# Will this change to a Trainium2 kernel pass its check?

The kernel runs 4 model parts in a row (aimv2, gmlpb, mamba370, rnnt) on the 8 cores of one Trainium2 chip. It is written with Tile and Bass and kept as a source tree under src/, which a build step joins into one file. The check builds it, runs it in the instruction-level simulator with the race detector on, and compares the outputs with a reference. The source before the change passes.

## The change

~~~diff
--- a/src/aimv2/attention.py
+++ b/src/aimv2/attention.py
@@ -9,7 +9,7 @@
 from src.common.pe import Feed, flip_out, warm
 from src.common.lanes import Ring
 from src.common.section import behind, finished, section
-from src.gmlpb.position import permute
+from src.gmlpb.position import pad, permute
 WEIGHTS = (3, 5, 9)
 PIECES = (0, 0, 0, 3, 3, 3, 3, 3, 4, 4)
 def attention(k):
@@ -50,6 +50,9 @@
                 scores.step()
         norm.run(between)
         consts.rest(k)
+        k.pool.hold(nc.gpsimd)
+        padded = pad(k, nc.gpsimd, k.pool, "recv2")
+        k.pool.hold(nc.gpsimd)
         permute(k, range(4, 8))
         feed.add(project(k, 0, 2, norm, k.bank[2], scaled[0]), project(k, 1, 2, norm, k.bank[3], scaled[1]))
         for n in (0, 0, 1, 0, 0, 1) + (0,) * 8:
@@ -85,6 +88,7 @@
         end = attend.place(2)
         finished(k, "send1a", (k.dve, placed))
         finished(k, "send1b", (k.dve, end))
+        finished(k, "recv2", (k.pool, padded))
         finished(k, list(vectors.PLAN), (vector_lane, rows))
         finished(k, ["xo_0", "xo_1", "gm_0", "gm_1"], (own_lane, own))
         behind(k)
--- a/src/aimv2/dense.py
+++ b/src/aimv2/dense.py
@@ -7,7 +7,7 @@
 from src.common.section import finished, section
 from src.gmlpb import dense_in
 from src.gmlpb.loads import constants
-from src.gmlpb.position import Turn
+from src.gmlpb.position import Turn, pad
 from src.mamba370 import weights
 ISSUE = {1: "down01", 2: "win1", 3: "win0", 5: "wout1"}
 def dense(k):
@@ -27,6 +27,7 @@
         def behind(g):
             if g == 0:
                 vectors.turn(k, k.bank[6:8])
+                pad(k, nc.vector, k.dve, "wposT")
             if g in ISSUE:
                 k.stream.issue(ISSUE[g])
             if g == 1:
@@ -64,7 +65,7 @@
         dense_in.gelu_first(k, counts, banks)
         for _ in range(2):
             turned = turn.copy(nc.vector, k.dve)
-        last = warm(k, k.bank[4], 14)
+        last = warm(k, k.bank[4], 18)
         finished(k, ["wposT", "bank0", "bank1"], turned, (k.pe, last))
         finished(k, "bank2", (k.act, done[2]), (k.pe, last))
 
--- a/src/gmlpb/plan.py
+++ b/src/gmlpb/plan.py
@@ -6,7 +6,7 @@
 PLAN = {
     **{f"wpp{i}": (WPP[i], [ABC, CORES, ABC], BF16) for i in range(8)},
     "y1": (W + 15552, [ABC, DIM], BF16),
-    "wposT": (W + 20480, [ABC, CORES, T], BF16),
+    "wposT": (W + 20480, [128, CORES, T], BF16),
     "gs": (W + 41728, [ABC, HALF], BF16),
     "bs": (W + 44800, [ABC, HALF], BF16),
     "brow": (W + 47872, [128, HALF], BF16),
@@ -19,7 +19,7 @@
     "prod": (W + 55968, [ABC, 16, ABC], BF16),
     "gvn": (W + 59040, [ABC, HALF], BF16),
     "uT": (W + 62112, [ABC, 16, ABC], BF16),
-    "recv2": (RECV + 2560, [ABC, CORES, 192], BF16),
+    "recv2": (RECV + 2560, [128, CORES, 192], BF16),
     "recv3_0": (RECV + 5632, [ABC, CORES, ABC], BF16),
     "recv3_1": (RECV + 7168, [ABC, CORES, ABC], BF16),
 }
--- a/src/gmlpb/position.py
+++ b/src/gmlpb/position.py
@@ -1,4 +1,6 @@
 from src.common.dims import A, AB, ABC, BF16
+def pad(k, engine, lane, name):
+    return lane(engine.memset(k[name][ABC:128], 0.0))
 def permute(k, tiles):
     g = k.nc.gpsimd
     for t in tiles:
@@ -26,5 +28,5 @@
         t, ps, count = self.open.pop(0)
         k.pe.hold(engine, count)
         copy = engine.copy if engine is k.nc.scalar else engine.tensor_copy
-        return lane, lane(copy(k["wposT"][:, :, ABC * t:ABC * t + ABC], ps))
+        return lane, lane(copy(k["wposT"][0:ABC, :, ABC * t:ABC * t + ABC], ps))
 
--- a/src/schedule.py
+++ b/src/schedule.py
@@ -2,6 +2,7 @@
 from src.aimv2.attention import attention
 from src.aimv2.dense import dense
 from src.common import exchange, outputs
+from src.common.dims import ABC
 from src.gmlpb import loads as gmlpb_loads
 from src.gmlpb.dense_out import dense_out
 from src.gmlpb.spatial import spatial
@@ -25,7 +26,7 @@
     turn = "R e S t -> S e R t"
     exchange.send(k, (k["recv1a"][:], k["send1a"][:], turn), (k["recv1b"][:], k["send1b"][:], turn))
     dense(k)
-    exchange.send(k, (k["recv2"][:], k["gvn"][:].rearrange("p (s f) -> p s f", s=8), "R t S f -> S t R f"))
+    exchange.send(k, (k["recv2"][0:ABC], k["gvn"][:].rearrange("p (s f) -> p s f", s=8), "R t S f -> S t R f"))
     spatial(k)
     exchange.send(k, *[(k[f"recv3_{q}"][:], k[f"send3_{q}"][:], "R f S t -> S f R t") for q in range(2)])
     dense_out(k)
~~~

## Review

The change pads two tiles, wposT and recv2, to 128 partitions with memsets on Vector and GpSimd and adds one finished record, for recv2. Which lines of src/ name recv2, wposT or pad?

~~~text
$ grep -rnE 'recv2|wposT|\bABC =|gvn|import.*pad|RECV' src
src/aimv2/plan.py:2:from src.common.arena import CONST, EXTRA, RECV
src/aimv2/plan.py:23:    "send1a": (RECV + 14848, [128, 8, ABC], BF16),
src/aimv2/plan.py:28:    "recv1a": (RECV, [128, 8, ABC], BF16),
src/aimv2/plan.py:29:    "recv1b": (RECV + 1536, [128, 8, D], BF16),
src/aimv2/dense.py:56:        finished(k, "gvn", (k.dve, send))
src/aimv2/dense.py:68:        finished(k, ["wposT", "bank0", "bank1"], turned, (k.pe, last))
src/schedule.py:28:    exchange.send(k, (k["recv2"][:], k["gvn"][:].rearrange("p (s f) -> p s f", s=8), "R t S f -> S t R f"))
src/common/arena.py:6:RECV = 6 * KB
src/gmlpb/dense_in.py:44:    v, vn, st = k["gv"], k["gvn"], k["gstats"]
src/gmlpb/plan.py:1:from src.common.arena import EXTRA, RECV
src/gmlpb/plan.py:9:    "wposT": (W + 20480, [ABC, CORES, T], BF16),
src/gmlpb/plan.py:20:    "gvn": (W + 59040, [ABC, HALF], BF16),
src/gmlpb/plan.py:22:    "recv2": (RECV + 2560, [ABC, CORES, 192], BF16),
src/gmlpb/plan.py:23:    "recv3_0": (RECV + 5632, [ABC, CORES, ABC], BF16),
src/gmlpb/plan.py:24:    "recv3_1": (RECV + 7168, [ABC, CORES, ABC], BF16),
src/gmlpb/position.py:29:        return lane, lane(copy(k["wposT"][:, :, ABC * t:ABC * t + ABC], ps))
src/gmlpb/spatial.py:8:        recv, wposT, one = k["recv2"], k["wposT"], k["ones"]
src/gmlpb/spatial.py:15:                    nc.tensor.matmul(ps[0:ABC, 0:384], recv[:, c, TILE * q:TILE * q + TILE], wposT[:, c, 384 * th:384 * th + 384], start=c == 0, stop=False)
src/mamba370/plan.py:1:from src.common.arena import EXTRA, RECV
src/mamba370/plan.py:11:    "recv4": (RECV + 8704, [128, CORES, 4, AB], BF16),
src/mamba370/plan.py:36:    "recv5_0": (RECV + 12800, [128, CORES, AB], BF16),
src/mamba370/plan.py:37:    "recv5_1": (RECV + 13824, [128, CORES, AB], BF16),
~~~

The grep listed recv2 at RECV + 2560, wposT at W + 20480, and a matmul in src/gmlpb/spatial.py line 15 that takes whole partitions of both. What stands around that matmul, and which waits precede it?

~~~text
$ cat -n src/gmlpb/spatial.py | sed -n '1,70p'
1	from src.aimv2.down import first_sums
2	from src.common.dims import ABC
3	from src.common.section import behind, finished, section
4	from src.gmlpb.config import TILE
5	def spatial(k):
6	    nc, pe = k.nc, k.pe
7	    with section(k, "gmlpb_spatial"):
8	        recv, wposT, one = k["recv2"], k["wposT"], k["ones"]
9	        row = slice(64, 65)
10	        copied, started = [], False
11	        for q in range(2):
12	            for th in range(2):
13	                ps = k.bank[2 * q + th]
14	                for c in range(8):
15	                    nc.tensor.matmul(ps[0:ABC, 0:384], recv[:, c, TILE * q:TILE * q + TILE], wposT[:, c, 384 * th:384 * th + 384], start=c == 0, stop=False)
16	                n = pe(nc.tensor.matmul(ps[0:ABC, 0:384], one[row, 0:ABC], k["brow"][row, 384 * th:384 * th + 384], start=False, stop=True))
17	                if not started:
18	                    started = True
19	                    pe.hold(nc.sync, n)
20	                    k.stream.issue("down10")
21	                engine, lane = (nc.vector, k.dve) if th else (nc.scalar, k.act)
22	                pe.hold(engine, n)
23	                copy = engine.tensor_copy if th else engine.copy
24	                copied.append((lane, lane(copy(k[f"send3_{q}"][:, 4 * th:4 * th + 4, :], ps[0:ABC, 0:384].rearrange("p (c t) -> p c t", c=4)))))
25	        for q in range(2):
26	            finished(k, f"send3_{q}", copied[2 * q], copied[2 * q + 1])
27	        for b in range(4):
28	            finished(k, f"bank{b}", (pe, pe.n), copied[b])
29	        behind(k)
30	        first_sums(k, 1, k.bank[7], 0, 8)
~~~

The same grep put the copy into wposT in src/gmlpb/position.py and its finished record at src/aimv2/dense.py line 68. In which order does dense.py issue the callback behind, the turns and the records?

~~~text
$ cat -n src/aimv2/dense.py | sed -n '1,75p'
1	from src.aimv2.down import first_out, first_sums
2	from src.aimv2.gate_up import gate_up
3	from src.aimv2.project import norm, project
4	from src.common import vectors
5	from src.common.dims import ACT, GELU, LN_EXP, SILU
6	from src.common.pe import warm
7	from src.common.section import finished, section
8	from src.gmlpb import dense_in
9	from src.gmlpb.loads import constants
10	from src.gmlpb.position import Turn
11	from src.mamba370 import weights
12	ISSUE = {1: "down01", 2: "win1", 3: "win0", 5: "wout1"}
13	def dense(k):
14	    nc = k.nc
15	    with section(k, "aimv2_dense"):
16	        added, c = project(k)
17	        k.pe.hold(nc.sync, c)
18	        rows = constants(k, k.io[0])
19	        k.stream.issue("wpg")
20	        turn = Turn(k)
21	        turn.tiles(k.bank[4:6])
22	        ready = norm(k, added, c)
23	        k.stream.take(nc.vector)
24	        nc.scalar.preload_act_table_set(SILU)
25	        for _ in range(2):
26	            copied = turn.copy(nc.scalar, k.act)
27	        def behind(g):
28	            if g == 0:
29	                vectors.turn(k, k.bank[6:8])
30	            if g in ISSUE:
31	                k.stream.issue(ISSUE[g])
32	            if g == 1:
33	                weights.halves(k)
34	            if 2 <= g <= 4:
35	                weights.fold(k, g - 2)
36	        ready = gate_up(k, ready, behind)
37	        nc.scalar.preload_act_table_set(LN_EXP)
38	        k.act(nc.scalar.activation(k["hf"][:], k["hdt"][:, 1, :], ACT.Exp))
39	        copied[0].hold(nc.tensor, copied[1])
40	        k.dve.hold(nc.tensor, ready)
41	        halves = [(k.bank[b], slice(256 * i, 256 * i + 256)) for i, b in enumerate((0, 4))]
42	        counts = [first_sums(k, 0, bank, cols=cols) for bank, cols in halves]
43	        turn.tiles([k.bank[b] for b in (5, 7, 3, 6)])
44	        warm(k, k.bank[1], 4)
45	        ready = dense_in.norm_in(k, [lambda i=i, h=h: first_out(k, 0, *h, counts[i]) for i, h in enumerate(halves)], k.bank[4])
46	        nc.scalar.preload_act_table_set(GELU)
47	        for engine, lane in ((nc.scalar, k.act), (nc.scalar, k.act), (nc.vector, k.dve), (nc.vector, k.dve)):
48	            copied = turn.copy(engine, lane)
49	        k.io[0].hold(nc.tensor, rows)
50	        k.io[0].hold(nc.vector, rows)
51	        done = dense_in.second_half(k, ready, k.bank[0:3])
52	        nc.scalar.preload_act_table_set(LN_EXP)
53	        c = dense_in.norm_second(k, done)
54	        ready = dense_in.rstd_second(k, c)
55	        send = dense_in.scale_second(k, ready)
56	        finished(k, "gvn", (k.dve, send))
57	        nc.scalar.preload_act_table_set(GELU)
58	        banks = [k.bank[b] for b in (3, 6, 7, 5)]
59	        copied[0].hold(nc.tensor, copied[1])
60	        k.act.hold(nc.tensor, done[0])
61	        counts = dense_in.first_half(k, banks)
62	        k.act.hold(nc.tensor, done[2])
63	        turn.tiles(k.bank[0:2])
64	        dense_in.gelu_first(k, counts, banks)
65	        for _ in range(2):
66	            turned = turn.copy(nc.vector, k.dve)
67	        last = warm(k, k.bank[4], 14)
68	        finished(k, ["wposT", "bank0", "bank1"], turned, (k.pe, last))
69	        finished(k, "bank2", (k.act, done[2]), (k.pe, last))
~~~

The lines read show the matmul of src/gmlpb/spatial.py line 15 contracting over all partitions of recv2 and wposT, so pads count. Which tiles of this plan overlap RECV + 2560 to RECV + 5632 and W + 20480?

~~~text
$ cat -n src/aimv2/plan.py | sed -n '1,80p'
1	from src.aimv2.config import DIM, T, TILES
2	from src.common.arena import CONST, EXTRA, RECV
3	from src.common.arena import WORK as W
4	from src.common.dims import ABC, BF16, D, F32, OWN
5	XN, PT = 4, 8
6	PLAN = {
7	    "hT": (W, [128, 8, T], BF16),
8	    "wqkv": (W + 20480, [128, 8, 3, 128], BF16),
9	    "qT": (W + 26624, [128, T], BF16),
10	    "kT": (W + 29184, [128, T], BF16),
11	    "v": (W + 31744, [128, 10, 132], BF16),
12	    "garows": (W + 34400, [8, 128], BF16),
13	    "ga": (W + 34400 + 256, [128, 8], F32),
14	    "stats1": (W + 34688, [128, 2, 16], F32),
15	    "junk": (W + 34816, [128, DIM], BF16),
16	    **{f"xn{i}": (W + 36864 + 2048 * i, [128, DIM], BF16) for i in range(XN)},
17	    **{f"xt{i}": (W + 45056 + 2048 * i, [128, DIM], BF16) for i in range(TILES)},
18	    **{f"pT{i}": (W + 38912 + 1024 * i, [128, 512], BF16) for i in range(PT)},
19	    "diag": (W + 47104, [128, 4, 128], BF16),
20	    "nmb0": (W + 48128, [128, 512], BF16),
21	    "nmb1": (W + 49152, [128, 512], BF16),
22	    "mixn": (W + 50176, [128, 4, 128], BF16),
23	    "send1a": (RECV + 14848, [128, 8, ABC], BF16),
24	    "send1b": (EXTRA + 6144, [128, 8, D], BF16),
25	    "mx": (CONST + 5216, [128, 10, 4], F32),
26	    "nm": (CONST + 5376, [128, 10], F32),
27	    "rinv": (CONST + 5440, [128, 12], F32),
28	    "recv1a": (RECV, [128, 8, ABC], BF16),
29	    "recv1b": (RECV + 1536, [128, 8, D], BF16),
30	    "x1_0": (W, [ABC, DIM], F32),
31	    "x1_1": (W + 4096, [128, 512], F32),
32	    "h2_0": (W + 6144, [ABC, DIM], BF16),
33	    "h2_1": (W + 8192, [128, 512], BF16),
34	    "h2T": (W + 9216, [128, 8, OWN], BF16),
35	    "y0_0": (W + 12352, [ABC, DIM], BF16),
36	    "y0_1": (W + 14400, [128, 512], BF16),
37	    "stats2": (W + 15424, [128, 16], F32),
38	    "hid": (W + 32768, [128, 22, OWN], BF16),
39	    "sg0": (W + 39808, [128, 3, OWN], BF16),
40	    "sg1": (W + 40768, [128, 3, OWN], BF16),
41	    "xo_0": (W + 59136, [ABC, DIM], BF16),
42	    "xo_1": (W + 61184, [128, 512], BF16),
43	    "gm_0": (W + 62208, [ABC, DIM], BF16),
44	    "gm_1": (W + 64256, [128, 512], BF16),
45	}
~~~

The plan shows wqkv, qT, kT and v over wposT bytes during attention. No line printed so far shows what orders them. What do section, finished and behind do?

~~~text
$ cat -n src/common/section.py | sed -n '1,27p'
1	from contextlib import contextmanager
2	@contextmanager
3	def section(k, name):
4	    for lane in k.lanes:
5	        lane.restart()
6	    k.stream.restart()
7	    k.used, k.early, done = {}, {}, {}
8	    with k.tc.tile_critical(name=name, done=done):
9	        yield
10	        ends = [(lane, lane.n) for lane in k.lanes if lane.n and lane not in k.loose]
11	        for tensor_name, tensor in k.used.items():
12	            for lane, count in k.early.get(tensor_name, ends):
13	                done.setdefault((lane.sem, count), []).append(tensor[:])
14	        for lane in k.lanes:
15	            if lane.n:
16	                done.setdefault((lane.sem, lane.n), [])
17	    k.used = None
18	def finished(k, names, *at):
19	    for n in [names] if isinstance(names, str) else names:
20	        k.early[n] = at
21	def behind(k):
22	    t = k["scrap"]
23	    k.dve(k.nc.vector.memset(t[0:1, 0:1], 0.0))
24	    k.act(k.nc.scalar.copy(t[32:33, 0:1], k["eps"][32:33, :]))
25	    if k.pool.n:
26	        k.pool.hold(k.nc.gpsimd)
27	        k.pool(k.nc.gpsimd.memset(t[64:65, 0:1], 0.0))
~~~

The recv2 exchange now names partitions 0 to ABC. How does send order its remote writes against earlier writers of the tile?

~~~text
$ cat -n src/common/exchange.py | sed -n '1,22p'
1	from concourse import mybir
2	from concourse.replica_groups import get_cc_xor_peer_info
3	CORES = [list(range(8))]
4	ENGINES = 4 * 16 + 4 * 8
5	def send(k, *moves):
6	    with k.tc.collective(replica_groups=CORES, shared_outs=[m[0] for m in moves], sems=len(moves)) as cc:
7	        for sem, (out, src, pattern) in zip(cc.sems, moves):
8	            pattern, *sizes = pattern.split(";")
9	            how = "rearrange" if "S" in pattern.split("->")[0] else "repeat"
10	            sizes = {name: int(n) for name, n in (s.split("=") for s in sizes)}
11	            count = cc.remote_dma_broadcast_einops(out, src, remote_sem=sem, sizes=sizes or None, **{how: pattern})
12	            cc.wait_inc(sem, count, acquire=[out])
13	def to_first(k, *sets):
14	    with k.tc.collective(replica_groups=CORES, shared_outs=[s[0] for s in sets], sems=len(sets), stream="outputs", alternate_barrier_sems=True) as cc:
15	        for arm in k.tc.SwitchCoreId([mybir.EngineType.Pool], n=128):
16	            rank = arm.logical % 8
17	            peer = get_cc_xor_peer_info(arm.logical, rank, node_id_4=arm.node_id_4)
18	            for sem, (buffer, parts) in zip(cc.sems, sets):
19	                for place, src in parts:
20	                    cc.remote_dma(place(rank), src, remote_sem=sem, pid=peer.peer_pid, routing_id=peer.peer_routing_id, dma_engine_mask=peer.peer_dma_mask)
21	                if rank == 0:
22	                    cc.wait_inc(sem, len(parts) * ENGINES, acquire=[buffer])
~~~

Section hands Tile full tensors with lane counts, and send shares just the partitions it is given, so ordering of the pad bytes hangs on Tile. ABC and D remain open too. Where does docs/ describe done, shared_outs and acquire?

~~~text
$ grep -rnE 'shared_outs|tile_critical|acquire=' docs
(library or docs, not printed)
~~~

Which dimensions and which constants are defined in src/common?

~~~text
$ grep -rnE '^[A-Z0-9_, ]+ = |^ +("|\*\*).*(RECV|CONST|EXTRA|R |W ) ?\+?' src/common
src/common/outputs.py:3:HALF = 5
src/common/arena.py:3:KB = 1024
src/common/arena.py:4:TOTAL = 206 * KB
src/common/arena.py:5:CONST = 0
src/common/arena.py:6:RECV = 6 * KB
src/common/arena.py:7:WORK = 22 * KB
src/common/arena.py:8:RING = 86 * KB
src/common/arena.py:9:SLOT = 8 * KB
src/common/arena.py:10:SLOTS = 14
src/common/arena.py:11:EXTRA = RING + SLOT * SLOTS
src/common/dims.py:2:BF16, F32 = mybir.dt.bfloat16, mybir.dt.float32
src/common/dims.py:3:ACT, ALU, AX = mybir.ActivationFunctionType, mybir.AluOpType, mybir.AxisListType
src/common/dims.py:4:CORES = 8
src/common/dims.py:5:LN_EXP, SILU, GELU, SIGMOID = "natural_log_exp_and_others", "silu_and_others", "gelu_apprx_tanh_and_others", "sigmoid_and_others"
src/common/dims.py:6:STEPS, SEQ = 10, 6
src/common/dims.py:7:A, B, C, D = 60, 4, 32, 64
src/common/dims.py:8:AB, ABC, OWN = A + B, A + B + C, A + B + C + D
src/common/consts.py:3:PLAN = {
src/common/consts.py:4:    "ident": (CONST, [128, 128], BF16),
src/common/consts.py:5:    "ones": (CONST + 256, [128, 128], BF16),
src/common/consts.py:6:    "causal": (CONST + 512, [128, 128], BF16),
src/common/consts.py:7:    "identf": (CONST + 768, [128, 128], F32),
src/common/consts.py:8:    "eps": (CONST + 2944, [128, 1], F32),
src/common/consts.py:9:    "fold": (CONST + 2976, [128, 128], F32),
src/common/consts.py:10:    "fold4": (CONST + 4672, [128, 128], F32),
src/common/consts.py:11:    "scrap": (CONST + 5184, [128, 1], F32),
src/common/consts.py:12:    "causalf": (CONST + 5504, [128, 128], F32),
src/common/consts.py:13:    "onef": (CONST + 6016, [128, 1], F32),
src/common/consts.py:14:    "heads": (CONST + 6048, [12, 4], BF16),
src/common/vectors.py:5:FIRST = {"gmlpb_g_a0": 0, "gmlpb_b_a0": 4, "mamba370_g_a": 8, "mamba370_g_o": 16, "taps": 32, "rnnt_g_m": 48, "rnnt_b_m": 52, "rnnt_b_mup": 56, "rnnt_b_in": 72}
src/common/vectors.py:6:ROWS = 84
src/common/vectors.py:7:PLAN = {
src/common/vectors.py:8:    "rows": (CONST + 3488, [ROWS, 128], BF16),
src/common/vectors.py:9:    "cols": (CONST + 1280, [128, ROWS], F32),
src/common/vectors.py:10:    "urows": (CONST + 4032, [16, 96], BF16),
src/common/vectors.py:11:    "ucols": (CONST + 4224, [96, 16], F32),
src/common/vectors.py:12:    "skip": (CONST + 4288, [128, 2], BF16),
src/common/vectors.py:13:    "hdt": (CONST + 4320, [128, 2, 4], BF16),
src/common/vectors.py:14:    "hf": (CONST + 4352, [128, 4], F32),
src/common/vectors.py:15:    "h0": (CONST + 1664, [SEQ, 512], BF16),
(43 lines in all)
~~~

The new Vector pad is issued in the callback that dense.py passes to gate_up. Where does gate_up call it, and which counts does it return around it?

~~~text
$ cat -n src/aimv2/gate_up.py | sed -n '1,43p'
1	from src.aimv2.config import HID_GROUPS
2	from src.common.dims import ACT, ALU, OWN
3	from src.common.lanes import Ring
4	def _weight(k, which, f):
5	    if f < 20:
6	        name = f"{('gate', 'up')[which]}{f // 4}"
7	        return name, k[name][:, :, 128 * (f % 4):128 * (f % 4) + 128]
8	    return "gu5", k["gu5"][:, which, :, 128 * (f - 20):128 * (f - 20) + 128]
9	def gate_up(k, ready, behind):
10	    nc, pe, act, dve = k.nc, k.pe, k.act, k.dve
11	    h2T, hid = k["h2T"], k["hid"]
12	    banks = Ring([(k.bank[2 * i], k.bank[2 * i + 1]) for i in range(2)])
13	    for lane, c in ready:
14	        lane.hold(nc.tensor, c)
15	    read, sg_read = {}, {}
16	    for g, (f0, cnt) in enumerate(HID_GROUPS):
17	        pair = banks.take(nc.tensor)
18	        for which in range(2):
19	            for i in range(cnt):
20	                name, w = _weight(k, which, f0 + i)
21	                k.stream.ready(nc.tensor, name)
22	                for kt in range(8):
23	                    last = nc.tensor.matmul(pair[which][:, OWN * i:OWN * i + OWN], w[:, kt, :], h2T[:, kt, :], start=kt == 0, stop=kt == 7)
24	            c = pe(last)
25	            for i in range(cnt):
26	                f = f0 + i
27	                if f % 4 == 3 and f < 20 or f == 21:
28	                    name, _ = _weight(k, which, f)
29	                    if name != "gu5" or which:
30	                        k.stream.release(name, pe, c)
31	            read[which] = c
32	        sg = k[f"sg{g % 2}"]
33	        view = [p[:, 0:OWN * cnt].rearrange("p (i t) -> p i t", t=OWN) for p in pair]
34	        pe.hold(nc.scalar, read[0])
35	        if g >= 2:
36	            dve.hold(nc.scalar, sg_read[g - 2])
37	        c = act(nc.scalar.activation(sg[:, 0:cnt], view[0], ACT.Silu))
38	        act.hold(nc.vector, c)
39	        pe.hold(nc.vector, read[1])
40	        sg_read[g] = dve(nc.vector.tensor_tensor(hid[:, f0:f0 + cnt], sg[:, 0:cnt], view[1], ALU.mult))
41	        banks.give((act, c), (dve, sg_read[g]))
42	        behind(g)
43	    return dve.n
~~~

The docs grep pointed to 02-tile.md lines 118 to 140 for critical sections. What do these lines say a section waits for, and what done orders?

~~~text
$ cat -n docs/trainium-docs/programming-models/02-tile.md | sed -n '78,157p'
(library or docs, not printed)
~~~

02-tile.md lines 116 to 157 say that with done= Tile holds back each body instruction until work issued before the section on that instruction's tensors is over. For tensors that alloc_sbuf_tensor_at put on shared bytes under different names, Tile treats accesses in ordinary code, and accesses on the two sides of a section's edge, as overlapping accesses to one tensor. Values are counted from the section's entry, so several sections may use one semaphore. The Vector pad is issued at g equal to 0 after the multiply of gate_up. Which counts on k.dve are consumed as assumed positions in dense_in.py, and which tiles does the Tensor engine read there?

~~~text
$ cat -n src/gmlpb/dense_in.py | sed -n '1,72p'
1	from src.common.dims import ABC, ACT, ALU
2	from src.common.pe import flip, flip_out
3	from src.common.norms import moments, rstd
4	from src.common.vectors import column
5	from src.gmlpb.config import DIM, HALF, TILE, U_GROUPS
6	def _weight(k, f, n):
7	    out = []
8	    while n:
9	        step = min(n, 1024 - f % 1024)
10	        out.append((f"win{f // 1024}", f % 1024, step))
11	        f, n = f + step, n - step
12	    return out
13	def norm_in(k, halves, bank):
14	    nc, dve, act = k.nc, k.dve, k.act
15	    x, st, xn = k["y0_0"], k["gstats"], k["gxn"]
16	    c = moments(k, st[:, 0:2], st[:, 8:20], ((dve, add(), x[:, 256 * i:256 * i + 256]) for i, add in enumerate(halves)))
17	    act.hold(nc.vector, rstd(k, st[:, 2:3], st[:, 1:2], [(dve, c)]))
18	    c = dve(nc.vector.tensor_scalar(xn[:], x[:, 0:DIM], st[:, 0:1], st[:, 2:3], ALU.subtract, ALU.mult))
19	    dve.hold(nc.tensor, c)
20	    view, c = flip(k, bank, xn[:], ABC, 4)
21	    return flip_out(k, k["ghT"][:], view, c, column(k, "gmlpb_g_a0", 8))
22	def second_half(k, ready, banks):
23	    nc, pe, act = k.nc, k.pe, k.act
24	    done = []
25	    for j in range(3):
26	        ps = banks[j]
27	        (name, c0, n), = _weight(k, HALF + 512 * j, 512)
28	        k.stream.ready(nc.tensor, name)
29	        for kt in range(4):
30	            k.dve.hold(nc.tensor, ready - 3 + kt)
31	            nc.tensor.matmul(ps[0:ABC, :], k["ghT"][:, kt, :], k[name][:, kt, c0:c0 + n], start=kt == 0, stop=False)
32	        c = pe(nc.tensor.matmul(ps[0:ABC, :], k["ones"][32:33, 0:ABC], k["brow"][32:33, 512 * j:512 * j + 512], start=False, stop=True))
33	        pe.hold(nc.scalar, c)
34	        done.append(act(nc.scalar.activation(k["gv"][:, 512 * j:512 * j + 512], ps[0:ABC, :], ACT.Gelu_apprx_tanh)))
35	    return done
36	def norm_second(k, done):
37	    st = k["gstats"]
38	    return moments(k, st[:, 0:2], st[:, 8:26], ((k.act, done[j], k["gv"][:, 512 * j:512 * j + 512]) for j in range(3)))
39	def rstd_second(k, ready):
40	    st = k["gstats"]
41	    return rstd(k, st[:, 2:3], st[:, 1:2], [(k.dve, ready)])
42	def scale_second(k, ready):
43	    nc, dve = k.nc, k.dve
44	    v, vn, st = k["gv"], k["gvn"], k["gstats"]
45	    k.act.hold(nc.vector, ready)
46	    dve(nc.vector.tensor_scalar(vn[:], v[:], st[:, 0:1], st[:, 2:3], ALU.subtract, ALU.mult))
47	    dve.hold(nc.vector)
48	    dve(nc.vector.tensor_tensor(vn[:], vn[:], k["gs"][:], ALU.mult))
49	    dve.hold(nc.vector)
50	    return dve(nc.vector.tensor_tensor(vn[:], vn[:], k["bs"][:], ALU.add))
51	def first_half(k, banks):
52	    nc, pe, out = k.nc, k.pe, []
53	    for g, (u0, cnt) in enumerate(U_GROUPS):
54	        ps = banks[g]
55	        for i in range(cnt):
56	            f = TILE * (u0 + i)
57	            for name, c0, n in _weight(k, f, TILE):
58	                k.stream.ready(nc.tensor, name)
59	                lo = (1024 * int(name[3]) + c0) - f
60	                o = ps[lo:lo + n, TILE * i:TILE * i + ABC]
61	                for kt in range(4):
62	                    last = nc.tensor.matmul(o, k[name][:, kt, c0:c0 + n], k["ghT"][:, kt, :], start=kt == 0, stop=kt == 3)
63	        out.append(pe(last))
64	    for j in range(3):
65	        k.stream.release(f"win{j}", pe, pe.n)
66	    return out
67	def gelu_first(k, counts, banks):
68	    for g, (u0, cnt) in enumerate(U_GROUPS):
69	        k.pe.hold(k.nc.scalar, counts[g])
70	        for i in range(cnt):
71	            last = k.nc.scalar.activation(k["uT"][:, u0 + i, :], banks[g][0:ABC, TILE * i:TILE * i + TILE], ACT.Gelu_apprx_tanh, bias=k["ucols"][:, u0 + i:u0 + i + 1])
72	        k.act(last)
~~~

Counting back from a Vector count, as dense_in.py line 30 does with ready - 3 + kt, would be upset by a new increment between. It takes ready from a flip_out issued after gate_up. What do warm and flip_out hold and count in pe.py?

~~~text
$ cat -n src/common/pe.py | sed -n '1,40p'
1	from src.common.dims import ALU, BF16
2	def mm(k, out, lhsT, rhs, start, stop=False):
3	    return k.nc.tensor.matmul(out, lhsT, rhs, start=start, stop=stop, skip_group_check=True)
4	def flip(k, bank, src, n, tiles, width=128):
5	    step = 1024 // tiles
6	    ps = bank[:].bitcast(BF16).rearrange("p (t n) -> p t n", n=step)
7	    for t in range(tiles):
8	        last = k.nc.tensor.transpose(ps[0:width, t, 0:n], src[:, width * t:width * t + width], k["ident"][0:n, 0:n])
9	    return ps[0:width, :, 0:n], k.pe(last)
10	def flip_out(k, out, view, count, cols=None):
11	    k.pe.hold(k.nc.vector, count)
12	    if cols is None:
13	        return k.dve(k.nc.vector.tensor_copy(out, view))
14	    tiles = view.shape[1]
15	    for t in range(tiles):
16	        c = k.dve(k.nc.vector.tensor_scalar(out[:, t, :], view[:, t, :], cols[:, t:t + 1], cols[:, tiles + t:tiles + t + 1], ALU.mult, ALU.add))
17	    return c
18	class Feed:
19	    def __init__(self, *pieces):
20	        self.queue = list(pieces)
21	    def add(self, *pieces):
22	        self.queue += pieces
23	    def take(self, n=1):
24	        for i in range(n):
25	            while self.queue:
26	                try:
27	                    next(self.queue[0])
28	                    break
29	                except StopIteration:
30	                    self.queue.pop(0)
31	            else:
32	                return i
33	        return n
34	    def drain(self):
35	        while self.take():
36	            pass
37	def warm(k, bank, n, columns=512):
38	    for _ in range(n):
39	        last = k.nc.tensor.matmul(bank[:, 0:columns], k["ones"][:], k["ones"][:, 0:1].to_broadcast([128, columns]), start=True, stop=True)
40	    return k.pe(last)
~~~

Lines 37 to 40 of pe.py answer the question for warm: it adds one PE increment whatever n is, and flip_out counts its own Vector instructions. What does the check say about the pads, whose ordering at the section edges rests on the rules of 02-tile.md?

## Verdict

1. The change makes spatial.py line 15 contract 128 partitions instead of ABC = 60 + 4 + 32 = 96; with partitions 96 to 127 zero in both operands they add nothing. The two memsets cover all columns.
2. Memory: recv1b ends at RECV + 1536 + 8*64*2 = RECV + 2560, where recv2 starts; recv2 ends 8*192*2 = 3072 bytes later at RECV + 5632, where recv3_0 starts. wposT shares bytes with wqkv, qT, kT and v of attention, already for partitions 0 to 95. The instructions of dense that access wposT wait for earlier users of its aliases (02-tile.md lines 153 and 154, for tensors placed by alloc_sbuf_tensor_at under different names).
3. recv2: the pad is counted on pool and recorded at its own value. The send writes partitions 0 to 95, disjoint from the pad, and spatial waits for both the acquire and the recorded value. Counts run from each entry, so restart of the lane is harmless.
4. wposT: the Vector pad comes before the last Vector copies, whose count is recorded, so that value covers it. The ACT and Vector copies write partitions 0 to 95.
5. Counts: the pad falls before gate_up returns dve.n, and dense_in.py line 30 counts back from a later flip_out. The pool holds wait for earlier GpSimd work, so no cycle arises. warm adds one PE increment for 14 or 18 matmuls.
6. The heaviest risk, still resting on documentation, is the edge order of the recv2 pad against the PE reads; it likely holds.

Forecast: passes.

## The check

~~~text
tile_stack_aimv2_gmlpb_mamba370_rnnt.py: 49 modules, 1987 lines
Relative error of output 0 in the simulator: 3.386e-03
Relative error of output 1 in the simulator: 5.366e-03
Relative error of output 2 in the simulator: 7.172e-03
Relative error of output 3 in the simulator: 8.438e-03
1 passed
~~~

## What the pass rests on

The check passed, with no race reported on the pads or the send. The order tested now is that the wposT pad stands in dense, ahead of the recorded Vector count. Does the race detector report the kernel when the pad stands in the body of spatial instead, with no hold between Vector and PE?

The wposT pad belongs to the dense section, before the last Vector copy whose count is recorded for wposT, so Tile makes the Tensor engine of spatial wait for a value that covers the memset. Inside one section Tile adds no waits between instructions. With the memset placed in the body of spatial, Vector writes partitions 96 to 127 while the matmul of spatial.py line 15 reads them, and no hold on k.dve separates the two. The run should fail with a RaceCondition between the memset and the matmul over wposT.

~~~diff
--- a/src/aimv2/dense.py
+++ b/src/aimv2/dense.py
@@ -27,7 +27,6 @@
         def behind(g):
             if g == 0:
                 vectors.turn(k, k.bank[6:8])
-                pad(k, nc.vector, k.dve, "wposT")
             if g in ISSUE:
                 k.stream.issue(ISSUE[g])
             if g == 1:
--- a/src/gmlpb/spatial.py
+++ b/src/gmlpb/spatial.py
@@ -2,11 +2,13 @@
 from src.common.dims import ABC
 from src.common.section import behind, finished, section
 from src.gmlpb.config import TILE
+from src.gmlpb.position import pad
 def spatial(k):
     nc, pe = k.nc, k.pe
     with section(k, "gmlpb_spatial"):
         recv, wposT, one = k["recv2"], k["wposT"], k["ones"]
         row = slice(64, 65)
+        pad(k, nc.vector, k.dve, "wposT")
         copied, started = [], False
         for q in range(2):
             for th in range(2):
~~~

Data race, likely: the build should succeed and the race detector should raise RaceCondition for the Vector memset of wposT against a Tensor engine read in spatial. Less likely, the matmul runs first and the check reports uninitialized or conflicting bytes.

~~~text
tile_stack_aimv2_gmlpb_mamba370_rnnt.py: 49 modules, 1988 lines
E   concourse.bass_interp.WorkerRaceCondition: Worker process crashed during simulation: 2 (exit code 1), 3 (exit code 1), 4 (exit code 1), 6 (exit code 1), 7 (exit code 1), 8 (exit code 1)
E   Worker 2 raised bass_rust.RaceCondition: Single-core race (core 1)
E   READ(timed_kernel/wposT_1349) without proper synchronization with prior op WRITE(timed_kernel/wposT_1349) which is DVE instruction #156, but this READ is only synchronized with DVE instructions through #155.
E   Prior Instruction I-2179 : DVE Memset wait:S[DMAHOSTGEN0_88]>=16 out=[dt.uint32@timed_kernel/wposT_1349_set+294912:[[3072, 32], [1, 3072]]] mode=Const constant=0  update:S[dve]++1 layer=timed_kernel
E   Current Instruction I-2180 :  PE Matmult wait:S[DMAHOSTGEN1_88]>=32 out=[dt.float32@bank0_set:[[512, 96], [1, 384]]] in=[dt.bfloat16@timed_kernel/wposT_1349_set:[[6144, 128], [1, 384]], dt.bfloat16@timed_kernel/recv2_581_set:[[1536, 128], [1, 96]]] start_tensor_calc=True stop_tensor_calc=False tile_size=(128, 128) tile_position=(0, 0)  layer=timed_kernel
E   Prior WRITE AP: PhysicalAccessPattern(ap=[[3072, 32], [1, 3072]], offset=294912, dtype=dt.uint32, dynamic_ap_info=None, memref='timed_kernel/wposT_1349', memsetref='timed_kernel/wposT_1349_set', shape_register=None, bass_ap=None)
E   Current READ AP: PhysicalAccessPattern(ap=[[6144, 128], [1, 384]], offset=0, dtype=dt.bfloat16, dynamic_ap_info=None, memref='timed_kernel/wposT_1349', memsetref='timed_kernel/wposT_1349_set', shape_register=None, bass_ap=None)
E   Shadow view of prior WRITE:1507
E   Shadow view of current READ:1524
E   Prior Instruction Traceback:
E     File "test_sim_stack_aimv2_gmlpb_mamba370_rnnt.py", line 1161, in test_tile_stack_aimv2_gmlpb_mamba370_rnnt
E       _rtest()
E     File "test_sim_stack_aimv2_gmlpb_mamba370_rnnt.py", line 867, in test_tile_stack_aimv2_gmlpb_mamba370_rnnt
E       _ret = tile_stack_aimv2_gmlpb_mamba370_rnnt_kernel(tc, ins, outs)
E     File "src/main.py:26, in tile_stack_aimv2_gmlpb_mamba370_rnnt_kernel
E       schedule__run(k)
E     File "src/schedule.py:30, in schedule__run
E       gmlpb_spatial__spatial(k)
E     File "src/gmlpb/spatial.py:11, in gmlpb_spatial__spatial
E       gmlpb_position__pad(k, nc.vector, k.dve, "wposT")
E     File "src/gmlpb/position.py:3, in gmlpb_position__pad
E       return lane(engine.memset(k[name][common_dims__ABC:128], 0.0))
E   Current Instruction Traceback:
E     File "test_sim_stack_aimv2_gmlpb_mamba370_rnnt.py", line 1161, in test_tile_stack_aimv2_gmlpb_mamba370_rnnt
E       _rtest()
E     File "test_sim_stack_aimv2_gmlpb_mamba370_rnnt.py", line 867, in test_tile_stack_aimv2_gmlpb_mamba370_rnnt
E       _ret = tile_stack_aimv2_gmlpb_mamba370_rnnt_kernel(tc, ins, outs)
E     File "src/main.py:26, in tile_stack_aimv2_gmlpb_mamba370_rnnt_kernel
E       schedule__run(k)
E     File "src/schedule.py:30, in schedule__run
E       gmlpb_spatial__spatial(k)
E     File "src/gmlpb/spatial.py:17, in gmlpb_spatial__spatial
E       nc.tensor.matmul(ps[0:common_dims__ABC, 0:384], recv[:, c, gmlpb_config__TILE * q:gmlpb_config__TILE * q + gmlpb_config__TILE], wposT[:, c, 384 * th:384 * th + 384], start=c == 0, stop=False)
E   caused by RuntimeError: in instruction I-2180: OpDebugInfo(OpDebugInfoData { op_name: None, tensorizer_id: None, filename: Some("tile_stack_aimv2_gmlpb_mamba370_rnnt.py"), lineno: Some(1295), bass_funcname: Some("gmlpb_spatial__spatial"), kernel_name: Some("test_tile_stack_aimv2_gmlpb_mamba370_rnnt:timed_kernel"), 
E   (The other workers' errors are in this exception's `raised`, and on stderr.)
1 failed
~~~

## Why

In the changed kernel, the callback in src/aimv2/dense.py issues the Vector memset of wposT partitions 96 to 127 ahead of the last Vector copies into wposT. Their dve count is recorded for wposT, with a PE count, and the matmul that reads the pad stands in a later section. That kernel passed. With the memset moved into the body of src/gmlpb/spatial.py and no hold on dve before the matmul, the run ended in a RaceCondition: the PE matmul of line 17 was synchronized with DVE instructions through #155, while the memset was #156. The runs do not isolate the recorded dve count, the recv2 record or the two pool holds. In these runs, the wposT pad passed in the earlier section, before the recorded copies, and raced in the matmul's own section without a hold.

Read before the verdict: src/gmlpb/spatial.py:1-70, src/aimv2/dense.py:1-75, src/aimv2/plan.py:1-80, src/common/section.py:1-27, src/common/exchange.py:1-22, src/aimv2/gate_up.py:1-43, docs/trainium-docs/programming-models/02-tile.md:78-157, src/gmlpb/dense_in.py:1-72, src/common/pe.py:1-40.
